# Will this change to a Trainium2 kernel pass its check?

The kernel runs 3 model parts in a row (qformer, siglip, santa) on the 8 cores of one Trainium2 chip. It is written with Tile and Bass and kept as a source tree under src/, which a build step joins into one file. The check builds it, runs it in the instruction-level simulator with the race detector on, and compares the outputs with a reference. The source before the change passes.

## The change

~~~diff
--- a/src/common/order.py
+++ b/src/common/order.py
@@ -1,7 +1,7 @@
 from contextlib import contextmanager
 ENGINES = ("pe", "act", "dve", "pool")
 RING = 8
-LEAVE = 1200
+LEAVE = 2400
 VECTORS = 3
 class Lines:
     def __init__(self, tc):
--- a/src/qformer/layer.py
+++ b/src/qformer/layer.py
@@ -49,7 +49,7 @@
         s.banks([started], *FIRST)
         s.keep([started], plan.x, plan.b_o, kit.consts.eye, kit.consts.ones)
         s.rest(*plan.mem_pairs, plan.memT, plan.w_ck, plan.w_o, kit.consts.zeros)
-    stream.batch("vec2", gate)
+    stream.batch("w_cq", gate)
 THIRD = range(0, 7), range(7, 11)
 THIRD_BANK = 7
 def first_close(kit, plan, wires, stream):
@@ -169,7 +169,7 @@
     wires.post("parts", [scatter(plan.parts[:, :], plan.part[:, :], "R (S r) n -> S (R r) n")])
 def hand_over(kit, plan, wires, stream, next_plan):
     consts = kit.consts
-    stream.batch("w_o c of siglip", kit.lines.opened + 1)
+    stream.batch("w_o b of siglip", kit.lines.opened + 1)
     with section(kit, "fold") as s:
         s.gate(delay=LEAVE)
         weights.bias(s, next_plan, 2, range(weights.FIRST))
--- a/src/santa/layer.py
+++ b/src/santa/layer.py
@@ -1,5 +1,5 @@
 from src.common.exchange import scatter
-from src.common.matmul import pace, touch, warm
+from src.common.matmul import pace, preload, touch, warm
 from src.common.order import section
 from src.santa import attention, close, project
 from src.santa.plan import distances
@@ -9,22 +9,27 @@
         distances(s, plan)
 def columns(kit, plan, wires, pack, received):
     with section(kit, "santa_project") as s:
-        s.early("act", plan.hT[:, 1, :], cols=pack.col("b_a of santa"))
-        s.early("dve", plan.hT)
+        s.early("act", plan.xT[:, 6, :])
+        s.early("dve", plan.xT)
         s.early("dve", plan.sent)
-        joined = project.join(s, plan, 0)
-        project.start(s, plan)
+        biased = project.bias(s, plan, pack, 1, project.KV, range(16))
+        project.keep_bias(s, plan, 7, project.Q)
+        kept = project.keep_bias(s, plan, 1, project.KV, [biased])
+        preload(s, kit.ACT.Exp)
+        added = project.add(s, plan, pack, range(project.EARLY, project.AGAIN))
+        merged = project.scale_kv(s, plan, pack)
         far = attention.start_scores(s, plan)
+        project.start(s, plan, kept)
         pace(s, 1, 3)
-        arrived = project.arrive(s, plan, pack, received)
-        s.wait("pe", joined)
+        arrived = project.arrive(s, plan, received)
+        s.wait("pe", added, merged)
         sent = project.project(s, plan, arrived)
         s.keep([sent], plan.sent)
         s.banks([sent], 2, 3)
-        s.banks([joined], 0)
+        s.banks([kept], 7, 1)
         s.banks([far], 5, 6)
         s.keep([far], plan.own, plan.far)
-        s.rest(received, plan.hT, plan.w, plan.b, pack.cols)
+        s.rest(received, plan.xT, plan.w, plan.w_in, plan.kv_in, plan.b, plan.b_in, pack.cols, pack.thin)
         s.rest(kit.consts.ones)
         s.tail("dve")
     wires.post("qkv", [scatter(plan.received[:, :, :], plan.sent[:, :], "R (S b) n -> S b R n")])
--- a/src/santa/plan.py
+++ b/src/santa/plan.py
@@ -7,10 +7,12 @@
         lay = kit.line_up
         for name, tensor in {
             **lay("a4", {"t_w": bf(128, c.TILES, c.COLS + 2 * c.THIN)}),
+            **lay("a1", {"t_w_in": bf(128, c.ONCE_TILES, c.COLS + 2 * c.THIN), "kv_in": bf(128, c.TILES, 2 * c.THIN),
+                         "t_b_in": bf(1, c.COLS + 2 * c.THIN)}),
             **lay("a3", {"t_k": bf(128, 6, 5, 128), "t_v": bf(128, c.BLOCK, 3, 128)}),
             **lay("act", {"t_kT": bf(128, c.BLOCK, c.KEYS), "t_w_o": bf(128, c.TILES, c.COLS),
                           "w_kv": bf(2 * c.TILES, 128 * c.THIN)}),
-            **lay("kv", {"t_hT": bf(128, c.TILES, c.ROWS), "t_q": bf(128, c.BLOCK, 32), "k_row": bf(c.BLOCK, 128)}),
+            **lay("kv", {"t_xT": bf(128, c.ONCE_TILES, c.ROWS), "t_q": bf(128, c.BLOCK, 32), "k_row": bf(c.BLOCK, 128)}),
             **lay("row", {"t_p": bf(128, 2, c.KEYS), "t_pT": bf(128, 3, c.BLOCK * c.HEADS)}),
             **lay("row", {"far": bf(2, 6, c.KEYS)}, at=7168),
             **lay(
--- a/src/santa/project.py
+++ b/src/santa/project.py
@@ -1,26 +1,58 @@
-from src.common.matmul import affine_col, chain, copy, flips
+from src.common.matmul import ACT, ALU, chain, copy, flips
 from src.santa import config as c
-def start(s, plan):
-    out, n = s.kit.f32(2)[: c.ROWS, : c.COLS + 2 * c.THIN], c.ROWS
-    s.op("pe", (), s.kit.pe.matmul, out, s.kit.consts.ones[:, :n], plan.b[:, :], start=True, stop=False)
+AGAIN = c.TILES - c.ONCE_TILES
+EARLY = 5
+FIRST = 6
+Q, KV = slice(0, c.COLS), slice(c.COLS, c.COLS + 2 * c.THIN)
 def turn_kv(s, plan, bank):
     spots = s.kit.bf16(bank)[:, : 2 * c.THIN * c.TILES].rearrange("p (n i) -> p n i", n=c.THIN)
     return flips(s, [(spots[:, n, :], plan.w_kv[:, n :: c.THIN]) for n in range(c.THIN)])
-def join(s, plan, bank):
-    turned = s.kit.bf16(bank)[:, : 2 * c.THIN * c.TILES].rearrange("p (n i k) -> p k i n", i=2, k=c.TILES)
-    return copy(s, "dve", plan.w[:, :, c.COLS :].rearrange("p k (i n) -> p k i n", i=2), turned)
-def arrive(s, plan, pack, received):
-    grouped = received[:, 0:6, :].rearrange("p R (k r) -> p k R r", k=c.ONCE_TILES)
-    marks = []
-    for t in range(c.TILES):
-        out = plan.hT[:, t, :].rearrange("p (R r) -> p R r", r=16)
-        cols = pack.col("g_a of santa", t), pack.col("b_a of santa", t)
-        engine = ("dve", "act")[t % 2 and t < 13]
-        marks.append(affine_col(s, engine, out, grouped[:, t % c.ONCE_TILES, :, :], *cols))
+def join(s, plan, bank, turned):
+    spots = s.kit.bf16(bank)[:, : 2 * c.THIN * c.TILES].rearrange("p (n i k) -> p k i n", i=2, k=c.TILES)
+    return copy(s, "act", plan.w[:, :, KV].rearrange("p k (i n) -> p k i n", i=2), spots, [turned])
+def gain(pack, t):
+    return pack.col("g_a of santa", t)
+def scale(s, plan, pack):
+    for t in range(EARLY):
+        mark = copy(s, "dve", plan.w_in[:, t, Q], plan.w[:, c.ONCE_TILES + t, Q], scale=gain(pack, c.ONCE_TILES + t))
+    added = add(s, plan, pack, range(EARLY), [mark])
+    for t in (*range(c.ONCE_TILES + EARLY, c.TILES), *range(AGAIN, c.ONCE_TILES)):
+        out, more = plan.w_in[:, t % c.ONCE_TILES, Q], {"scale": gain(pack, t)}
+        scaled = s.op("act", (), s.kit.act.activation, out, plan.w[:, t, Q], ACT.Identity, **more)
+    return added, scaled
+def add(s, plan, pack, tiles, after=()):
+    s.wait("dve", *after)
+    for t in tiles:
+        out = plan.w_in[:, t, Q]
+        mark = s.op("dve", (), s.kit.dve.scalar_tensor_tensor, out, plan.w[:, t, Q], gain(pack, t), out, ALU.mult, ALU.add)
+    return mark
+def scale_kv(s, plan, pack):
+    dve, first = s.kit.dve, pack.spot("g_a of santa", 0).start
+    gains = pack.cols[:, first : first + c.TILES].unsqueeze(2).to_broadcast([128, c.TILES, 2 * c.THIN])
+    scaled = s.op("dve", (), dve.tensor_tensor, plan.kv_in[:, :, :], plan.w[:, :, KV], gains, ALU.mult)
+    parts = plan.kv_in[:, :AGAIN, :], plan.kv_in[:, c.ONCE_TILES :, :]
+    s.op("dve", [scaled], dve.tensor_tensor, plan.w_in[:, :AGAIN, KV], *parts, ALU.add)
+    return copy(s, "dve", plan.w_in[:, AGAIN:, KV], plan.kv_in[:, AGAIN : c.ONCE_TILES, :])
+def bias(s, plan, pack, bank, cols, tiles):
+    out = s.kit.f32(bank)[0:1, cols]
+    if 0 in tiles:
+        chain(s, out, [(s.kit.consts.ones[:, 0:1], plan.b[:, cols])], stop=False)
+    pairs = [(pack.thin_col("b_a of santa", t), plan.w[:, t, cols]) for t in tiles]
+    return chain(s, out, pairs, start=False, stop=c.TILES - 1 in tiles)
+def keep_bias(s, plan, bank, cols, after=()):
+    return copy(s, "act", plan.b_in[:, cols], s.kit.f32(bank)[0:1, cols], after)
+def start(s, plan, kept):
+    out, n = s.kit.f32(2)[: c.ROWS, : KV.stop], c.ROWS
+    s.op("pe", [kept], s.kit.pe.matmul, out, s.kit.consts.ones[:, :n], plan.b_in[:, :], start=True, stop=False)
+def arrive(s, plan, received):
+    grouped, marks = received[:, 0:6, :].rearrange("p R (k r) -> p k R r", k=c.ONCE_TILES), []
+    for engine, tiles in (("dve", slice(0, 2)), ("dve", slice(2, 6)), ("act", slice(6, 9))):
+        out = plan.xT[:, tiles, :].rearrange("p k (R r) -> p k R r", r=16)
+        marks += [copy(s, engine, out, grouped[:, tiles, :, :])] * (tiles.stop - tiles.start)
     return marks
 def project(s, plan, arrived):
-    out = s.kit.f32(2)[: c.ROWS, : c.COLS + 2 * c.THIN]
-    pairs = [(plan.hT[:, t, :], plan.w[:, t, :]) for t in range(c.TILES)]
+    out = s.kit.f32(2)[: c.ROWS, : KV.stop]
+    pairs = [(plan.xT[:, t, :], plan.w_in[:, t, :]) for t in range(c.ONCE_TILES)]
     done = chain(s, out, pairs, start=False, each=arrived)
     return copy(s, "dve", plan.sent[:, :], out, [done])
 
--- a/src/schedule.py
+++ b/src/schedule.py
@@ -32,7 +32,7 @@
         three = SantaPlan(kit, two.end)
         loads = [*qformer_source(kit, one), *siglip_source(kit, two), *santa_source(kit, three)]
         vectors = [*qformer_vectors(kit, one), *siglip_vectors(kit, two), *santa_vectors(kit, two.pack)]
-        stream = Stream(kit, between(loads, vectors, "w_cq"))
+        stream = Stream(kit, between(loads, vectors, "w_co"))
         wires = Exchange(kit, one.posts())
         start(kit, one, two, three)
         stream.batch("w_ck", flight=5)
--- a/src/siglip/layer.py
+++ b/src/siglip/layer.py
@@ -38,7 +38,7 @@
     wires.push("mix3", sends, 8)
 def feed_forward(kit, plan, wires, stream, all_y0):
     rows, sums, banks, spots = (5, 6, 7), (3, 4, 2), (0, 6, 1), (7, 5, 0)
-    stream.batch("w_q of santa", kit.lines.opened + 1)
+    stream.batch("v of santa", kit.lines.opened + 1)
     with section(kit, "siglip_feed_forward") as s:
         s.gate(delay=LEAVE)
         preload(s, kit.ACT.Gelu_apprx_tanh)
@@ -73,27 +73,27 @@
         s.rest(kit.consts.eye, kit.consts.power, kit.consts.eye4, kit.consts.ones, kit.consts.ones4, kit.consts.zeros)
         s.tail("act", "dve")
     wires.post("parts3", [scatter(plan.parts[:, :], plan.part[:, :], "R (S r) n -> S (R r) n")])
-    with section(kit, "behind_parts3") as s:
-        gate = s.gate(delay=LEAVE)
-    stream.batch("v of santa", gate)
 def hand_over(kit, plan, wires, stream, next_plan):
     with section(kit, "siglip_fold") as s:
-        preload(s, kit.ACT.Exp)
         s.early("act", plan.y1)
         s.early("dve", plan.stats.tensors[0], plan.wide, plan.xn3T)
-        weights = project.turn_kv(s, next_plan, 0)
-        pace(s, 2, 1)
+        turned = project.turn_kv(s, next_plan, 0)
+        project.bias(s, next_plan, plan.pack, 7, project.Q, range(project.FIRST))
+        scaled = project.scale(s, next_plan, plan.pack)
+        joined = project.join(s, next_plan, 0, turned)
         summed, seen, rows = fold.rows(s, plan, (3, 4, 2))
         s.keep(summed[2:], plan.parts)
-        pace(s, 5, 1)
+        biased = project.bias(s, next_plan, plan.pack, 7, project.Q, range(project.FIRST, after.TILES))
         done = fold.hand_over(s, plan, 5, after.EPS, seen, rows)
         s.keep([done], plan.xn3T)
         s.keep(rows, plan.y1)
+        s.keep([*scaled, joined], next_plan.w_in, next_plan.w)
         s.banks(rows, 3, 2, 4)
-        s.banks([weights], 0)
+        s.banks([joined], 0)
         s.banks([done], 5)
-        s.rest(plan.y1, plan.wide, next_plan.w_kv, *plan.stats.tensors[:4])
-        s.rest(kit.consts.fold, kit.consts.eye, kit.consts.power)
+        s.banks([biased], 7)
+        s.rest(plan.y1, plan.wide, next_plan.w_kv, *plan.stats.tensors[:4], plan.pack.cols, plan.pack.thin, next_plan.b)
+        s.rest(kit.consts.fold, kit.consts.eye, kit.consts.power, kit.consts.ones)
         s.tail("act", "dve")
     wires.post("xn3", [gather(plan.all_xn3T[:, :, :], plan.xn3T[:, :], "R p n -> S p R n")])
     with section(kit, "siglip_widen") as s:
--- a/src/siglip/loads.py
+++ b/src/siglip/loads.py
@@ -5,11 +5,11 @@
     for i, name in enumerate(("w_q", "w_k", "w_v")):
         _, _, moves = by_threes(name, plan.w_qkv[:, i, :, :], ins["siglip_" + name])
         yield f"{name} of siglip", plan.w_qkv, moves
-    for name, first, end in (("a", 0, 2), ("b", 2, c.EARLY_O)):
+    for name, first, end in (("a", 0, 3), ("b", 3, c.EARLY_O)):
         yield f"w_o {name} of siglip", plan.w_o, mix_rows(plan.w_o[:, first:end, :], ins["siglip_w_o"], first, end)
-    yield "w_o c of siglip", plan.w_thin, thin_rows(kit, plan)
     yield by_threes("w_up a of siglip", plan.w_up, ins["siglip_w_up"], slice(0, c.EARLY_UP))
-    yield "w_o d of siglip", plan.w_o_late, mix_rows(plan.w_o_late[:, :, :], ins["siglip_w_o"], c.EARLY_O, 8)
+    yield "w_o c of siglip", plan.w_o_late, mix_rows(plan.w_o_late[:, :, :], ins["siglip_w_o"], c.EARLY_O, 8)
+    yield "w_o d of siglip", plan.w_thin, thin_rows(kit, plan)
     yield by_threes("w_up b of siglip", plan.w_up, ins["siglip_w_up"], slice(c.EARLY_UP, 3))
     full, n = (c.HIDDEN_TILES - 1) * 128, c.EARLY_DOWN
     tiles = ins["siglip_w_down"][:full, :].rearrange("(k p) n -> p k n", p=128)
~~~

## Review

The diff moves batches, changes load order and adds the tiles w_in, kv_in, b_in and xT. Which definitions, batch calls and placements does src/common/stream.py hold?

~~~text
$ grep -rnE 'def |\.batch\(|line_up|LEAVE|class ' src/common/stream.py
2:class Stream:
3:    def __init__(self, kit, loads):
5:    def batch(self, until, gate=None, flight=RING):
29:def unique(tensors):
31:def small(s, line, queue, loads):
35:def by_rows(name, tensor, src):
37:def by_threes(name, tensor, src, pieces=slice(None)):
41:def by_blocks(name, tensor, src):
43:def row(tensor, src, at=0):
~~~

The grep showed Stream.batch at line 5 of src/common/stream.py, but no batch call and no tile placement, since those lie in other files. The diff moves batch ends such as "w_o b of siglip" and "v of santa": how does batch issue loads, what does it wait for, and how does it count in flight?

~~~text
$ cat -n src/common/stream.py | sed -n '1,50p'
1	from src.common.order import RING, section
2	class Stream:
3	    def __init__(self, kit, loads):
4	        self.kit, self.todo, self.turn = kit, list(loads), 0
5	    def batch(self, until, gate=None, flight=RING):
6	        kit, started = self.kit, []
7	        with section(kit, "stream") as s:
8	            if gate is not None:
9	                kit.sp.wait_ge(kit.lines.gate, gate)
10	            name, vectors = None, {}
11	            while name != until:
12	                name, tensor, parts = self.todo.pop(0)
13	                if name.startswith("vec"):
14	                    vectors.setdefault(name, []).extend(t for t, _, _ in parts)
15	                    for _, dst, src in parts:
16	                        s.mark(name, kit.sp.dma_start(dst, src), 16)
17	                    continue
18	                marks = []
19	                for dst, src in parts:
20	                    line = f"load{self.turn % RING}"
21	                    self.turn += 1
22	                    if len(started) >= flight:
23	                        s.wait("sp", started[-flight])
24	                    started.append(s.mark(line, kit.sp.dma_start(dst, src), 16))
25	                    marks.append(started[-1])
26	                s.keep(marks, tensor)
27	            for line, tensors in vectors.items():
28	                s.keep([(line, s.count[line])], *unique(tensors))
29	def unique(tensors):
30	    return {id(tensor): tensor for tensor in tensors}.values()
31	def small(s, line, queue, loads):
32	    for _, dst, src in loads:
33	        mark = s.mark(line, s.engines[queue].dma_start(dst, src), 16)
34	    s.keep([mark], *unique(tensor for tensor, _, _ in loads))
35	def by_rows(name, tensor, src):
36	    return name, tensor, [(tensor[:, :, :], src.rearrange("(k p) n -> p k n", p=128))]
37	def by_threes(name, tensor, src, pieces=slice(None)):
38	    tiles = tensor[:, :, :].rearrange("p (c j) n -> p c j n", j=3)
39	    rows = src.rearrange("(c p j) n -> p c j n", p=128, j=3)
40	    return name, tensor, [(tiles[:, pieces, :, :], rows[:, pieces, :, :])]
41	def by_blocks(name, tensor, src):
42	    return name, tensor, [(tensor[:, :, :], src.rearrange("(p k) n -> p k n", p=128))]
43	def row(tensor, src, at=0):
44	    rows, n = tensor.shape[0], src.shape[0]
45	    src = src.unsqueeze(0)
46	    return tensor, tensor[:, at : at + n], src if rows == 1 else src.to_broadcast([rows, n])
~~~

The diff reorders the loads of w_o, w_o_late, w_thin and w_up in src/siglip/loads.py: at which regions does src/siglip/plan.py place these tiles?

~~~text
$ cat -n src/siglip/plan.py | sed -n '1,75p'
1	from src.common.arena import BF16, F32
2	from src.common.norm import Stats
3	from src.common.softmax import Soft
4	from src.common.vectors import Pack
5	from src.siglip import config as c
6	class Plan:
7	    def __init__(self, kit, vec_at):
8	        bf = lambda *shape: (list(shape), BF16)
9	        lay = kit.line_up
10	        for name, tensor in {
11	            **lay("a4", {"w_qkv": bf(128, 3, c.TILES, c.COLS), "b_qkv": bf(1, 3 * c.COLS)}),
12	            **lay("a2", {"s_w_o": bf(128, c.EARLY_O, c.DIM), "w_o_late": bf(128, 8 - c.EARLY_O, c.DIM), "w_thin": bf(128, c.DIM)}),
13	            **lay("a1", {"s_w_up": bf(128, c.TILES, c.HIDDEN)}),
14	            **lay("a0", {"w_down_a": bf(128, c.EARLY_DOWN, c.DIM), "w_down_b": bf(128, c.HIDDEN_TILES - c.EARLY_DOWN, c.DIM)}),
15	            **lay(
16	                "act",
17	                {
18	                    "xT": bf(128, c.ONCE_TILES, c.POSITIONS),
19	                    "s_q": bf(c.HEAD, c.HEADS, c.POSITIONS),
20	                    "s_k": bf(c.HEAD, c.HEADS, c.POSITIONS),
21	                    "s_v": bf(128, 2, 3 * c.HEAD),
22	                },
23	            ),
24	            **lay("act", {"w_in": bf(128, 3, c.ONCE_TILES, c.COLS), "b_in": bf(1, 3 * c.COLS)}, at=6144),
25	            **lay("act", {"s_p": bf(128, 4, c.POSITIONS), "s_pT": bf(128, c.HEADS, 2, c.POSITIONS)}, at=16896),
26	            **lay("act", {"hid_rows": bf(128, c.HIDDEN)}),
27	            **lay("kv", {"s_xn": bf(128, c.DIM), "hmT": bf(128, c.TILES, c.HALF), "s_hid": bf(128, c.HIDDEN_TILES, c.HALF)}),
28	            **lay("row", {"x1": bf(128, c.DIM), "wide": bf(16, c.DIM)}),
29	            **lay("wire", {"s_mix_a": bf(128, 2, c.HALF), "s_mix_b": bf(c.THIN, 2, c.HALF), "s_all_a": bf(128, 8, c.HALF),
30	                           "s_all_b": bf(128, c.HALF), "s_part": bf(128, c.DIM), "s_parts": bf(128, c.DIM)}, at=22080),
31	            **lay("wire", {"xn3T": bf(128, 16 * c.TILES), "all_xn3T": bf(128, 8, 16 * c.TILES), "x2_cols": bf(128, 256),
32	                           "y1_wide": bf(16, 2048), "y1": bf(32, c.DIM)}),
33	        }.items():
34	            setattr(self, name.removeprefix("s_"), tensor)
35	        self.all_y1 = kit.nc.dram_tensor("all_y1", [2, 8, 16, c.DIM], BF16)
36	        self.pack = Pack(kit, "pack", vec_at, c.PACKED, c.WIDE)
37	        at = vec_at + Pack.size(sum(c.PACKED.values()), sum(c.WIDE.values()))
38	        vectors = {"s_b_o": bf(1, c.DIM), "s_b_down": bf(1, c.DIM), "s_b_up": bf(1, c.HIDDEN)}
39	        vectors |= {"b_heads": ([c.HEAD, 4], F32), "b_mix_a": ([128, 1], F32), "b_mix_b": ([c.THIN, 1], F32)}
40	        self.b_o, self.b_down, self.b_up, self.b_heads, *self.b_mix = lay("vec", vectors, at).values()
41	        at += 2 * 2 * c.DIM + (2 * c.HIDDEN + 31) // 32 * 32 + 3 * 32
42	        self.soft = Soft(kit, "ss", "vec", at, 128, 4)
43	        self.stats = Stats(kit, "sn", "vec", at + Soft.size(4), 128, 7)
44	        self.end = at + Soft.size(4) + Stats.size(7)
45	    def w_out(self, t):
46	        return self.w_o[:, t, :] if t < c.EARLY_O else self.w_o_late[:, t - c.EARLY_O, :]
47	    def w_down(self, m):
48	        tile = self.w_down_a[:, m, :] if m < c.EARLY_DOWN else self.w_down_b[:, m - c.EARLY_DOWN, :]
49	        return tile[: c.hidden(m), :]
50	    def posts(self, before):
51	        return {
52	            "y0": [before.all_y0[:, :, :]],
53	            "mix3": [self.all_a[:, :, :], self.all_b[:, :]],
54	            "parts3": [self.parts[:, :]],
55	        }
~~~

Lines 5 to 27 of src/common/stream.py show batch waits for the gate where one is given, then issues loads in list order, at most flight back, and tiles share regions: s_w_up lies in a1, as the new t_w_in does, and w_in of siglip in act. In src/siglip/layer.py, from the diff's hunks: which sections read w_up, w_o_late and w_thin, and when does each release them?

~~~text
$ cat -n src/siglip/layer.py | sed -n '1,80p'
1	from src.common.exchange import gather, scatter
2	from src.common.matmul import pace, preload, touch
3	from src.common.mesh import half_mates
4	from src.common.order import LEAVE, section
5	from src.santa import config as after
6	from src.santa import project
7	from src.siglip import attention, close, fold, mlp, weights
8	from src.siglip import config as c
9	def attend(kit, plan, wires, received):
10	    with section(kit, "siglip_attention") as s:
11	        s.early("act", plan.xT[:, 5, :], cols=plan.b_mix[0][:, :])
12	        s.early("dve", plan.xT)
13	        added = weights.add(s, plan)
14	        pace(s, 6, 0)
15	        s.wait("pe", added)
16	        touch(s, 0, plan.w_in[:, 0, 0, :])
17	        q_out, k_out, v_done, scored, gathered = attention.project(s, plan, received)
18	        turned, exps, mixed = attention.attend(s, plan, scored, v_done)
19	        evacuated = attention.finish(s, plan, mixed)
20	        s.keep(evacuated[:1], plan.mix_a)
21	        s.keep(evacuated[1:], plan.mix_b)
22	        for n, bank in ((0, 1), (2, 5), (3, 6)):
23	            s.banks([turned[n]], bank)
24	        s.banks(k_out[1:], 4)
25	        s.banks([evacuated[0]], 2)
26	        s.banks([evacuated[1]], 3)
27	        s.banks([exps[3]], 7, 0)
28	        s.keep([*gathered, *k_out], received)
29	        s.rest(plan.xT, plan.w_in, plan.w_qkv, plan.pack.cols, plan.q, plan.k, plan.v, plan.p, plan.pT)
30	        s.rest(plan.b_heads, *plan.b_mix, *plan.soft.tensors)
31	        s.rest(kit.consts.eye)
32	        s.tail("act", "dve")
33	    def sends(rank):
34	        thin = plan.all_b[rank * c.THIN : (rank + 1) * c.THIN, :]
35	        for t in range(2):
36	            yield half_mates(t), plan.all_a[:, rank, :], plan.mix_a[:, t, :]
37	            yield half_mates(t), thin, plan.mix_b[:, t, :]
38	    wires.push("mix3", sends, 8)
39	def feed_forward(kit, plan, wires, stream, all_y0):
40	    rows, sums, banks, spots = (5, 6, 7), (3, 4, 2), (0, 6, 1), (7, 5, 0)
41	    stream.batch("w_q of santa", kit.lines.opened + 1)
42	    with section(kit, "siglip_feed_forward") as s:
43	        s.gate(delay=LEAVE)
44	        preload(s, kit.ACT.Gelu_apprx_tanh)
45	        close.residual(s, plan, rows, all_y0[:, 0, :], lambda: pace(s, 1, 1))
46	        touch(s, 1, plan.w_thin[:, 0:384])
47	        pace(s, 6, 1)
48	        def fill():
49	            mlp.start(s, plan, sums)
50	            mlp.bias(s, plan, 0, banks[0])
51	            pace(s, 4, 1)
52	        close.first(s, plan, 1)
53	        projected = close.project(s, plan, rows)
54	        kept, normed = close.norm(s, plan, rows, (1, 7, 5), projected, fill)
55	        mlp.bias(s, plan, 1, banks[1])
56	        hid = [mlp.up(s, plan, 0, banks[0], each=normed), mlp.up(s, plan, 1, banks[1])]
57	        mlp.residual(s, plan, sums, kept)
58	        mlp.bias(s, plan, 2, banks[2])
59	        turned = [mlp.turn(s, plan, 0, spots[0], hid[0])]
60	        hid.append(mlp.up(s, plan, 2, banks[2]))
61	        turned.append(mlp.turn(s, plan, 1, spots[1], hid[1]))
62	        for m in range(c.HIDDEN_TILES):
63	            if m == 4:
64	                turned.append(mlp.turn(s, plan, 2, spots[2], hid[2]))
65	            summed = mlp.down(s, plan, m, sums, turned[m // 4])
66	        out = mlp.finish(s, plan, sums, summed)
67	        s.keep(out, plan.part)
68	        for mark, bank in zip(out, sums):
69	            s.banks([mark], bank)
70	        s.banks([*hid, *turned], *banks, *spots)
71	        s.rest(plan.x1, plan.xn, plan.hmT, plan.hid, plan.hid_rows, plan.b_up, plan.all_a, plan.all_b, plan.w_o, plan.w_o_late, plan.w_thin, plan.w_up)
72	        s.rest(plan.w_down_a, plan.w_down_b, all_y0, plan.b_o, plan.b_down, plan.pack.cols, *plan.stats.tensors)
73	        s.rest(kit.consts.eye, kit.consts.power, kit.consts.eye4, kit.consts.ones, kit.consts.ones4, kit.consts.zeros)
74	        s.tail("act", "dve")
75	    wires.post("parts3", [scatter(plan.parts[:, :], plan.part[:, :], "R (S r) n -> S (R r) n")])
76	    with section(kit, "behind_parts3") as s:
77	        gate = s.gate(delay=LEAVE)
78	    stream.batch("v of santa", gate)
79	def hand_over(kit, plan, wires, stream, next_plan):
80	    with section(kit, "siglip_fold") as s:
~~~

The diff changes LEAVE and calls s.gate, s.early, s.keep and s.rest, all from src/common/order.py. What do gate with delay, early, keep, rest and the line counts do exactly?

~~~text
$ cat -n src/common/order.py | sed -n '1,80p'
1	from contextlib import contextmanager
2	ENGINES = ("pe", "act", "dve", "pool")
3	RING = 8
4	LEAVE = 1200
5	VECTORS = 3
6	class Lines:
7	    def __init__(self, tc):
8	        names = [*ENGINES, *(f"load{k}" for k in range(RING)), *(f"vec{k}" for k in range(VECTORS))]
9	        self.semaphores = {name: tc.alloc_semaphore(name) for name in names}
10	        self.gate, self.opened = tc.alloc_semaphore("gate"), 0
11	def whole(tensor):
12	    return tensor[tuple(slice(None) for _ in tensor.shape)]
13	class Section:
14	    def __init__(self, kit, lines, done):
15	        self.kit, self.lines, self.done = kit, lines, done
16	        self.count, self.reached, self.first, self.fixed = {}, {}, None, {}
17	        self.engines = {"pe": kit.pe, "act": kit.act, "dve": kit.dve, "pool": kit.pool, "sp": kit.sp}
18	    def mark(self, line, ins, by=1):
19	        ins.then_inc(self.lines[line], by)
20	        self.count[line] = self.count.get(line, 0) + by
21	        self.first = self.first or (line, self.count[line])
22	        return line, self.count[line]
23	    def wait(self, engine, *marks):
24	        for mark in marks:
25	            line, n = mark
26	            if self.reached.get((engine, line), 0) < n:
27	                self.engines[engine].wait_ge(self.lines[line], n)
28	                self.reached[engine, line] = n
29	    def op(self, engine, after, call, *args, **kwargs):
30	        self.wait(engine, *after)
31	        return self.mark(engine, call(*args, **kwargs))
32	    def early(self, engine, *tensors, cols=None):
33	        for tensor in tensors:
34	            spot = tensor[(slice(0, 1),) * len(tensor.shape)]
35	            if engine == "act":
36	                zeros, more = self.kit.consts.zeros, {} if cols is None else {"bias": cols[0:1, :]}
37	                func = self.kit.ACT.Copy if cols is None else self.kit.ACT.Identity
38	                mark = self.op("act", (), self.kit.act.activation, spot, zeros[0:1, 0:1], func, **more)
39	                self.keep([mark], zeros)
40	            else:
41	                mark = self.op(engine, (), self.engines[engine].memset, spot, 0.0)
42	        self.wait(engine, mark)
43	    def gate(self, *marks, delay=0):
44	        self.wait("pool", *marks)
45	        lines = self.kit.lines
46	        self.kit.pool.nop(**({"cycle_cnt": delay} if delay else {})).then_inc(lines.gate, 1)
47	        lines.opened += 1
48	        return lines.opened
49	    def keep(self, marks, *tensors):
50	        for t in tensors:
51	            if id(t) in self.kit.fixed:
52	                self.fixed[id(t)] = t
53	        for line, n in marks:
54	            more = [whole(t) for t in tensors if id(t) not in self.fixed]
55	            self.done.setdefault((self.lines[line], n), []).extend(more)
56	    def tail(self, *engines):
57	        kit, consts = self.kit, self.kit.consts
58	        for engine in engines:
59	            spot = consts.spill if engine == "act" else consts.blank
60	            if engine == "act":
61	                mark = self.op("act", (), kit.act.activation, spot[0:1, :], consts.zeros[0:1, 0:1], kit.ACT.Copy)
62	                self.keep([mark], consts.zeros)
63	            else:
64	                mark = self.op(engine, (), self.engines[engine].memset, spot[0:1, :], 0.0)
65	            self.keep([mark], spot)
66	    def rest(self, *tensors):
67	        self.keep([*self.count.items()], *tensors)
68	    def banks(self, marks, *numbers):
69	        self.keep(marks, *(self.kit.arena.banks[k] for k in numbers))
70	@contextmanager
71	def section(kit, name):
72	    done = {}
73	    with kit.tc.tile_critical(name=name, done=done):
74	        s = Section(kit, kit.lines.semaphores, done)
75	        yield s
76	        s.rest()
77	        if s.fixed:
78	            line, n = s.first
79	            done.setdefault((s.lines[line], n), []).extend(whole(t) for t in s.fixed.values())
~~~

The diff shows SantaPlan and passes "w_co" to between in src/schedule.py. In which order do start, the three layers and hand_over run, and what does between do with the name?

~~~text
$ cat -n src/schedule.py | sed -n '1,80p'
1	from concourse import mybir
2	from concourse.bass import ds
3	from src.common.arena import Arena
4	from src.common.consts import Consts
5	from src.common.exchange import Exchange
6	from src.common.kit import Kit
7	from src.common.matmul import preload
8	from src.common.order import section
9	from src.common.stream import Stream, small
10	from src.qformer import layer as qformer
11	from src.qformer.loads import early_vectors
12	from src.qformer.loads import late_vectors as qformer_vectors
13	from src.qformer.loads import source as qformer_source
14	from src.qformer.plan import Plan as QformerPlan
15	from src.santa import layer as santa
16	from src.santa.loads import late_vectors as santa_vectors
17	from src.santa.loads import rows as santa_rows
18	from src.santa.loads import source as santa_source
19	from src.santa.plan import Plan as SantaPlan
20	from src.santa.plan import constants as santa_constants
21	from src.siglip import layer as siglip
22	from src.siglip.loads import late_vectors as siglip_vectors
23	from src.siglip.loads import rows as siglip_rows
24	from src.siglip.loads import source as siglip_source
25	from src.siglip.plan import Plan as SiglipPlan
26	def run(tc, ins, outs):
27	    with tc.nc.sbuf_tensor("slab", [128, Arena.total()], mybir.dt.uint8), tc.manual_schedule():
28	        kit = Kit(tc, ins, outs, tc.nc.sbuf_base - Arena.total())
29	        kit.consts = Consts(kit)
30	        one = QformerPlan(kit)
31	        two = SiglipPlan(kit, one.end)
32	        three = SantaPlan(kit, two.end)
33	        loads = [*qformer_source(kit, one), *siglip_source(kit, two), *santa_source(kit, three)]
34	        vectors = [*qformer_vectors(kit, one), *siglip_vectors(kit, two), *santa_vectors(kit, two.pack)]
35	        stream = Stream(kit, between(loads, vectors, "w_cq"))
36	        wires = Exchange(kit, one.posts())
37	        start(kit, one, two, three)
38	        stream.batch("w_ck", flight=5)
39	        qformer.self_attention(kit, one, wires)
40	        qformer.source_rows(kit, one, stream)
41	        qformer.first_close(kit, one, wires, stream)
42	        qformer.cross_start(kit, one, wires)
43	        qformer.cross_attention(kit, one, wires)
44	        plain([*siglip_rows(kit, two), *santa_rows(kit, three)], kit)
45	        qformer.feed_forward(kit, one, wires, stream, two.pack)
46	        qformer.hand_over(kit, one, wires, stream, two)
47	        wires.close()
48	        wires = Exchange(kit, two.posts(one))
49	        qformer.rows_out(kit, one, wires)
50	        siglip.attend(kit, two, wires, one.all_xn0T)
51	        qformer.output(kit, one, wires)
52	        siglip.feed_forward(kit, two, wires, stream, one.all_y0)
53	        santa.prepare(kit, three)
54	        wires.close()
55	        wires = Exchange(kit, three.posts(two))
56	        siglip.hand_over(kit, two, wires, stream, three)
57	        santa.columns(kit, three, wires, two.pack, two.all_xn3T)
58	        siglip.rows_out(kit, two, wires)
59	        santa.attend(kit, three, wires, stream)
60	        siglip.output(kit, two, wires)
61	        santa.finish(kit, three, wires, two.x2_cols)
62	        wires.close()
63	        santa.output(kit, three)
64	def between(loads, vectors, name):
65	    at = [load[0] for load in loads].index(name) + 1
66	    return [*loads[:at], ("vec2", None, vectors), *loads[at:]]
67	def plain(loads, kit):
68	    assert len(loads) == 6
69	    for _, dst, src in loads:
70	        kit.sp.dma_start(dst, src)
71	def start(kit, one, two, three):
72	    with section(kit, "start") as s:
73	        zeros = kit.consts.fill(s)
74	        kit.read_half("dve")
75	        read = s.op("dve", (), kit.dve.memset, three.own32[:, ds(kit.half["dve"], 1)], 0.0)
76	        for line, loads in zip(("vec0", "vec1"), early_vectors(kit, one)):
77	            small(s, line, "act", loads)
78	        built = kit.consts.build(s)
79	        preload(s, kit.ACT.Exp, [zeros])
80	        two.pack.clear(s)
~~~

Line 35 of src/schedule.py puts vec2 into the load list after a named load, and line 41 of src/siglip/layer.py opens the batch before the section holding its gate. gate is a Pool nop, with a cycle count only where a delay such as LEAVE is given; keep, rest and banks attach tiles to counts. Which batches and tile regions exist over src/, and in what order are loads yielded?

~~~text
$ grep -rnE '\.batch\(|lay\("(act|a[0-4]|kv|wire)"|^    "?(yield|for name).*|ARENA|REGION|^(EARLY|HIDDEN|KEYS|COLS|THIN|TILES)\b' src
src/schedule.py:38:        stream.batch("w_ck", flight=5)
src/qformer/config.py:2:TILES = DIM // 128
src/qformer/config.py:7:COLS = HEAD * HEADS
src/qformer/config.py:12:HIDDEN = 768
src/qformer/layer.py:35:KEYS = range(0, 3), range(3, 11)
src/qformer/layer.py:52:    stream.batch("vec2", gate)
src/qformer/layer.py:56:    stream.batch("w_up", kit.lines.opened + 1)
src/qformer/layer.py:80:    for name in ("keys a", "keys b"):
src/qformer/layer.py:131:    stream.batch("w_o a of siglip", kit.lines.opened + 1)
src/qformer/layer.py:172:    stream.batch("w_o c of siglip", kit.lines.opened + 1)
src/qformer/layer.py:203:    stream.batch("w_o d of siglip", gate)
src/qformer/plan.py:30:        wide = list(lay("act", wide, at=3 * c.DIM * 2).values())
src/qformer/plan.py:32:        self.mem_pairs = list(lay("a0", {f"mem{i}": bf(128, 2, c.SOURCE_DIM) for i in range(2)}).values())
src/qformer/plan.py:35:        self.memT, self.w_2, self.v_2 = lay("a1", after).values()
src/qformer/plan.py:45:        self.w_up, self.w_down = lay("a3", {"w_up": bf(128, c.TILES, c.HIDDEN), "w_down": bf(128, c.TILES, c.DIM)}).values()
src/qformer/plan.py:63:        self.rows, self.wide = lay("act", {"rows0": ([32, c.DIM], F32), "wide0": bf(32, c.DIM)}, at=12288).values()
src/qformer/loads.py:10:    yield "x", plan.xs, [(plan.xs[:, :, :], ins["qformer_x"].rearrange("(i p) n -> p i n", p=128))]
src/qformer/loads.py:11:    yield from (load(by_blocks, name) for name in ("w_k", "w_q", "w_v"))
src/qformer/loads.py:12:    yield "w_o", plan.w_o, mix_rows(plan.w_o, ins["qformer_w_o"])
src/qformer/loads.py:14:    yield from ((f"mem{i}", pair, [(pair[:, :, :], source[i])]) for i, pair in enumerate(plan.mem_pairs))
src/qformer/loads.py:15:    yield from (load(by_blocks, name) for name in ("w_ck", "w_cv", "w_cq"))
src/qformer/loads.py:16:    yield "w_co", plan.w_co, mix_rows(plan.w_co, ins["qformer_w_co"])
src/qformer/loads.py:18:    yield "w_up", plan.w_up, [(plan.w_up[:, k, :], up[:, k, :]) for k in range(c.TILES)]
src/qformer/loads.py:19:    yield load(by_rows, "w_down")
src/qformer/loads.py:22:    for name in ("b_up", "b_co", "b_down", "g_m", "b_m", "g_c", "b_c"):
src/santa/config.py:2:TILES = DIM // 128
src/santa/config.py:9:COLS = OWN * HEAD
src/santa/config.py:10:THIN = 16
src/santa/config.py:12:KEYS = PAST + BLOCK
src/santa/layer.py:32:    stream.batch("w_o of santa", kit.lines.opened + 1)
src/santa/plan.py:9:            **lay("a4", {"t_w": bf(128, c.TILES, c.COLS + 2 * c.THIN)}),
src/santa/plan.py:10:            **lay("a3", {"t_k": bf(128, 6, 5, 128), "t_v": bf(128, c.BLOCK, 3, 128)}),
src/santa/plan.py:11:            **lay("act", {"t_kT": bf(128, c.BLOCK, c.KEYS), "t_w_o": bf(128, c.TILES, c.COLS),
src/santa/plan.py:13:            **lay("kv", {"t_hT": bf(128, c.TILES, c.ROWS), "t_q": bf(128, c.BLOCK, 32), "k_row": bf(c.BLOCK, 128)}),
src/santa/loads.py:7:    yield "w_kv of santa", plan.w_kv, [*zip(spots, tiles)]
src/santa/loads.py:8:    yield "w_q of santa", plan.w, [(plan.w[:, :, 0 : c.COLS], ins["santa_w_q"].rearrange("(k p) n -> p k n", p=128))]
src/santa/loads.py:11:    yield "v of santa", plan.v, [(plan.v[:, :, 0:2, :], pairs), (plan.v[0:64, :, 2, :], rest)]
src/santa/loads.py:12:    yield "k of santa", plan.k, [(plan.k[:, :, :, :], k.rearrange("(m i) (p j) e -> (i p) m j e", i=2, j=5))]
src/santa/loads.py:13:    yield by_rows("w_o of santa", plan.w_o, ins["santa_w_o"])
src/santa/loads.py:15:    for name in ("g_a", "b_a"):
(71 lines in all)
~~~

Besides the regions, the vec2 move needs the users of its vectors: line 35 of src/schedule.py named w_cq and the diff names w_co, while the qformer layer hunk batches until w_cq. In src/qformer/layer.py, which sections follow that batch, which tiles do they read, and where is the next batch opened?

~~~text
$ cat -n src/qformer/layer.py | sed -n '25,104p'
25	        s.banks(turned, 4, 0, 5, 3, 7)
26	        s.keep(mixed, plan.mix1)
27	        s.banks([mixed[0]], 6)
28	        s.banks([mixed[1]], 1)
29	        s.keep([marks[2]], plan.xs, plan.x, plan.xqT, plan.xsT, plan.w_q, plan.w_k, plan.w_v)
30	        s.keep([marks[2]], plan.q_a, plan.q_b, plan.k_a, plan.k_b)
31	        s.keep([marks[2]], plan.v, plan.p, plan.pT)
32	        s.rest(plan.cols_self, *plan.soft.tensors, consts.eye, consts.ones)
33	        s.tail("act", "dve")
34	    wires.push("mix1", lambda rank: [(half_mates(rank), plan.all1[:, rank // 2, :], plan.mix1[:, :])], 4)
35	KEYS = range(0, 3), range(3, 11)
36	KEYS_BANK = 2
37	def source_rows(kit, plan, stream):
38	    with section(kit, "source_rows") as s:
39	        started = close.residual(s, FIRST, plan.b_o, plan.x)
40	        touch(s, 3, plan.w_o[:, 5, 0:384])
41	        tiles = (0, 2, "act"), (1, 3, "dve"), (2, 4, "act"), (3, 0, "dve")
42	        out = [source.turn(s, plan, *tiles[0])]
43	        gate = s.gate(("pe", s.count["pe"]))
44	        out += [source.turn(s, plan, m, bank, engine) for m, bank, engine in tiles[1:]]
45	        out += [source.turn_rest(s, plan, m, bank, "dve") for m, bank in ((0, 7), (2, 5))]
46	        part = source.keys(s, plan, KEYS_BANK, KEYS[0], out[:4])
47	        for mark, bank in zip((*out, part), (2, 3, 4, 0, 7, 5, KEYS_BANK)):
48	            s.banks([mark], bank)
49	        s.banks([started], *FIRST)
50	        s.keep([started], plan.x, plan.b_o, kit.consts.eye, kit.consts.ones)
51	        s.rest(*plan.mem_pairs, plan.memT, plan.w_ck, plan.w_o, kit.consts.zeros)
52	    stream.batch("vec2", gate)
53	THIRD = range(0, 7), range(7, 11)
54	THIRD_BANK = 7
55	def first_close(kit, plan, wires, stream):
56	    stream.batch("w_up", kit.lines.opened + 1)
57	    with section(kit, "first_close") as s:
58	        paired = close.pair(s, plan, plan.all1)
59	        s.gate(paired)
60	        projected = close.project(s, plan, FIRST, plan.all1, plan.w_o, paired)
61	        joined, keys = [source.pair_weights(s, plan, half, w, "act") for half, w in enumerate((plan.w_ck, plan.w_cv))], []
62	        def fill():
63	            keys.append(source.keep_keys(s, plan, KEYS_BANK, source.keys(s, plan, KEYS_BANK, KEYS[1])))
64	            source.third_head(s, plan, THIRD_BANK, THIRD[0], joined)
65	        normed = close.norm(s, plan, FIRST, (0, 3), projected, plan.x1T, plan.cols_a, fill)
66	        third = source.keep_third(s, plan, THIRD_BANK, source.third_head(s, plan, THIRD_BANK, THIRD[1]))
67	        s.keep(keys, plan.ck_a)
68	        s.keep(third[:1], plan.ck_b)
69	        s.keep(third[1:], plan.v_2)
70	        s.banks(keys, KEYS_BANK)
71	        s.banks(third[1:], THIRD_BANK)
72	        s.keep([normed[2], normed[5]], plan.x1T)
73	        s.banks([normed[2]], 0)
74	        s.banks([normed[5]], 3)
75	        s.banks([normed[2], normed[5]], *FIRST)
76	        s.keep([paired, *projected], plan.all1)
77	        s.rest(plan.thirds, plan.xn, plan.w_o, plan.w_ck, plan.w_cv, plan.w_2, plan.memT)
78	        s.rest(plan.cols_a, *plan.stats.tensors, kit.consts.eye, kit.consts.power)
79	        s.tail("act", "dve")
80	    for name in ("keys a", "keys b"):
81	        wires.swap(name, source.swap(plan, name))
82	SCORES = (4, 0, 6)
83	VALUES = (2, 3)
84	ASKED, BACK = 3, 7
85	def cross_start(kit, plan, wires):
86	    with section(kit, "cross_start") as s:
87	        s.early("dve", plan.cq_a, plan.cq_b, plan.soft.nb, plan.soft.rc)
88	        asked = cross.queries(s, plan, ASKED)
89	        back = source.turn_back(s, plan, BACK, ())
90	        source.value(s, plan, 0, VALUES[0])
91	        scored = [cross.scores(s, plan, 0, SCORES[0], asked), cross.scores(s, plan, 1, SCORES[1], ())]
92	        first = source.value(s, plan, 1, VALUES[0])
93	        scored.append(cross.scores(s, plan, 2, SCORES[2], [back]))
94	        source.value(s, plan, 2, VALUES[1])
95	        second = source.value(s, plan, 3, VALUES[1])
96	        exps = [cross.soften(s, plan, 0, SCORES[0], scored[0])]
97	        out = [source.keep_values(s, plan, 0, VALUES[0], "act", first)]
98	        out.append(source.keep_values(s, plan, 2, VALUES[1], "act", second))
99	        exps.append(cross.soften(s, plan, 1, SCORES[1], scored[1]))
100	        turned = [cross.turn(s, plan, 0, (4,), cross.spread(s, plan, 0, exps[0]))]
101	        exps.append(cross.soften(s, plan, 2, SCORES[2], scored[2]))
102	        turned.append(cross.turn(s, plan, 1, (5,), cross.spread(s, plan, 1, exps[1])))
103	        turned = [turned[0]("dve"), turned[1]("act")]
104	        turned.append(cross.turn(s, plan, 2, (0, 1), cross.spread(s, plan, 2, exps[2]))("dve", "act"))
~~~

The grep showed seven visible batch sites and t_v of santa in a3, and the layer read showed vec2 can fall behind w_co in the next batch; the santa config was only partly shown. The batch until "v of santa" now precedes the feed-forward. In src/common, how large are a0 to a4, can a tile run over its region, and where are mix_rows, thin_col, copy and chain defined?

~~~text
$ grep -rnE '"a[0-4]"|"act"[:,]|def (line_up|total|mix_rows|thin_col|thin_rows|copy|chain|col|spot|clear|load)|assert|self\.thin|AREAS|SIZES|^(ALU|ACT|EARLY_O|EARLY_UP|EARLY_DOWN|DIM|HIDDEN|ONCE_TILES|HEAD|OWN|BLOCK|PAST)\b|from concourse.*(ACT|Activation)' src/common
src/common/norm.py:4:ALU = mybir.AluOpType
src/common/norm.py:5:ACT = mybir.ActivationFunctionType
src/common/norm.py:35:    if engine == "act":
src/common/norm.py:36:        return s.op("act", after, kit.act.activation, out, in_, ACT.Identity, bias=stats.nm, scale=stats.rs)
src/common/arena.py:6:    "act": 21760,
src/common/arena.py:7:    "a0": 22528,
src/common/arena.py:8:    "a1": 22528,
src/common/arena.py:9:    "a2": 26880,
src/common/arena.py:10:    "a3": 18432,
src/common/arena.py:11:    "a4": 9216,
src/common/arena.py:31:    def total():
src/common/arena.py:38:        assert at % 32 == 0 and at + need <= size, (name, zone, at, need, size)
src/common/arena.py:40:    def line_up(self, zone, items, at=0):
src/common/arena.py:55:        assert any(len(group) == 2 and group[0] == bank for group in BANKS)
src/common/order.py:2:ENGINES = ("pe", "act", "dve", "pool")
src/common/order.py:17:        self.engines = {"pe": kit.pe, "act": kit.act, "dve": kit.dve, "pool": kit.pool, "sp": kit.sp}
src/common/order.py:35:            if engine == "act":
src/common/order.py:38:                mark = self.op("act", (), self.kit.act.activation, spot, zeros[0:1, 0:1], func, **more)
src/common/order.py:60:            if engine == "act":
src/common/order.py:61:                mark = self.op("act", (), kit.act.activation, spot[0:1, :], consts.zeros[0:1, 0:1], kit.ACT.Copy)
src/common/consts.py:3:ALU = mybir.AluOpType
src/common/vectors.py:16:        self.thin = kit.place(f"{name}_thin", "vec", at + 1024 + (4 * count + 31) // 32 * 32, [128, count])
src/common/vectors.py:21:    def load(self, vector, src, row=0, at=0):
src/common/vectors.py:25:    def load_flat(self, vector, src):
src/common/vectors.py:30:    def load_wide(self, vector, src):
src/common/vectors.py:33:    def clear(self, s):
src/common/vectors.py:40:        copy(s, engine, self.thin[:, :], turned, [flipped])
src/common/vectors.py:43:        s.keep([done], self.cols, self.thin)
src/common/vectors.py:45:    def spot(self, vector, k):
src/common/vectors.py:49:    def col(self, vector, k=0, parts=slice(0, 128)):
src/common/vectors.py:51:    def thin_col(self, vector, k):
src/common/vectors.py:52:        return self.thin[:, self.spot(vector, k)]
src/common/matmul.py:2:ALU = mybir.AluOpType
src/common/matmul.py:3:ACT = mybir.ActivationFunctionType
src/common/matmul.py:4:def chain(s, out, pairs, after=(), start=True, stop=True, each=None):
src/common/matmul.py:18:def columns(s, bank, pieces, out, after=()):
src/common/matmul.py:28:    if engine == "act":
src/common/matmul.py:29:        return s.op("act", after, s.kit.act.activation, out, in_, ACT.Identity, bias=col)
src/common/matmul.py:36:    mark = s.op("act", after, s.kit.act.activation, consts.spill[:, :], consts.zeros[:, 0:1], func)
src/common/matmul.py:66:    if engine == "act":
(48 lines in all)
~~~

Line 3 of src/schedule.py imports Arena from src/common/arena.py, which answers where regions lie. What size and start has each of a0 to a4, act and kv, and does line_up check the end of a region?

~~~text
$ cat -n src/common/arena.py | sed -n '1,60p'
1	from concourse import mybir
2	BF16, F32 = mybir.dt.bfloat16, mybir.dt.float32
3	ZONES = {
4	    "const": 4480,
5	    "vec": 29440,
6	    "act": 21760,
7	    "a0": 22528,
8	    "a1": 22528,
9	    "a2": 26880,
10	    "a3": 18432,
11	    "a4": 9216,
12	    "kv": 7168,
13	    "row": 11264,
14	    "wire": 33088,
15	    "out": 4096,
16	}
17	BANKS = ((0, 1), (2,), (3,), (4, 5), (6, 7))
18	class Arena:
19	    def __init__(self, nc, slab):
20	        self.nc, self.base, self.at = nc, slab, {}
21	        offset = 0
22	        for name, size in ZONES.items():
23	            self.at[name] = (offset, size)
24	            offset += size
25	        self.size = offset
26	        self.banks = {}
27	        for group in BANKS:
28	            name = "bank" + "".join(map(str, group))
29	            self.banks |= dict.fromkeys(group, nc.alloc_psum_tensor(name, [128, 512 * len(group)], F32))
30	    @staticmethod
31	    def total():
32	        return sum(ZONES.values())
33	    def place(self, name, zone, at, shape, dtype=BF16):
34	        start, size = self.at[zone]
35	        need = mybir.dt.size(dtype)
36	        for n in shape[1:]:
37	            need *= n
38	        assert at % 32 == 0 and at + need <= size, (name, zone, at, need, size)
39	        return self.nc.alloc_sbuf_tensor_at(name, list(shape), dtype, offset=self.base + start + at)
40	    def line_up(self, zone, items, at=0):
41	        placed = {}
42	        for name, (shape, dtype) in items.items():
43	            placed[name] = self.place(name, zone, at, shape, dtype)
44	            need = mybir.dt.size(dtype)
45	            for n in shape[1:]:
46	                need *= n
47	            at += (need + 31) // 32 * 32
48	        return placed
49	    def f32(self, bank):
50	        first = next(group[0] for group in BANKS if bank in group)
51	        return self.banks[bank][:, (bank - first) * 512 : (bank - first + 1) * 512]
52	    def bf16(self, bank):
53	        return self.f32(bank).bitcast(BF16)
54	    def wide(self, bank):
55	        assert any(len(group) == 2 and group[0] == bank for group in BANKS)
56	        return self.banks[bank][:, :]
~~~

Lines 21 to 24 of src/common/arena.py lay the zones end to end and line 38 asserts each tile's end, so v in a3 cannot reach a2. No definition line of mix_rows was printed. The split of w_o now starts at row tile 3: where are mix_rows, thin_rows and copy defined, what is EARLY_O, and who reads w_thin and w_o?

~~~text
$ grep -rnE 'mix_rows|thin_rows|EARLY_(O|UP|DOWN) =|w_thin|def (copy|kept|half_rows|w_out)|copy\(.*scale=|w_out\(|^(ONCE_TILES|DIM|BLOCK|ROWS|OWN|POSITIONS|EARLY.*) =|HIDDEN = |^(ONCE_TILES|EARLY_O|TILES),' src
src/common/matmul.py:69:def copy(s, engine, out, in_, after=(), scale=None):
src/qformer/config.py:1:DIM = 768
src/qformer/config.py:4:POSITIONS = 256
src/qformer/config.py:9:OWN = 512
src/qformer/config.py:12:HIDDEN = 768
src/qformer/layer.py:8:ROWS = "R p n -> S p R n"
src/qformer/loads.py:12:    yield "w_o", plan.w_o, mix_rows(plan.w_o, ins["qformer_w_o"])
src/qformer/loads.py:16:    yield "w_co", plan.w_co, mix_rows(plan.w_co, ins["qformer_w_co"])
src/qformer/loads.py:24:def mix_rows(dst, src):
src/santa/config.py:1:DIM = 2048
src/santa/config.py:3:ONCE_TILES = 9
src/santa/config.py:4:ROWS = 96
src/santa/config.py:5:BLOCK = ROWS // 8
src/santa/config.py:8:OWN = 2
src/santa/attention.py:34:        q_out = copy(s, "dve", plan.q[:, i::2, 16 * i : 16 * i + 16], by_pair[:, i, :, :], [flipped], scale=c.SCALE)
src/siglip/config.py:1:DIM = 1152
src/siglip/config.py:5:POSITIONS = 256
src/siglip/config.py:10:HIDDEN = 1076
src/siglip/config.py:14:ONCE_TILES = ONCE // 128
src/siglip/config.py:19:EARLY_O = 7
src/siglip/config.py:20:EARLY_UP = 2
src/siglip/config.py:21:EARLY_DOWN = 5
src/siglip/layer.py:46:        touch(s, 1, plan.w_thin[:, 0:384])
src/siglip/layer.py:71:        s.rest(plan.x1, plan.xn, plan.hmT, plan.hid, plan.hid_rows, plan.b_up, plan.all_a, plan.all_b, plan.w_o, plan.w_o_late, plan.w_thin, plan.w_up)
src/siglip/close.py:15:        pairs = [(plan.all_a[:, t, :], plan.w_out(t)[:, at]) for t in range(8)] + [(plan.all_b[:, :], plan.w_thin[:, at])]
src/siglip/plan.py:12:            **lay("a2", {"s_w_o": bf(128, c.EARLY_O, c.DIM), "w_o_late": bf(128, 8 - c.EARLY_O, c.DIM), "w_thin": bf(128, c.DIM)}),
src/siglip/plan.py:45:    def w_out(self, t):
src/siglip/loads.py:9:        yield f"w_o {name} of siglip", plan.w_o, mix_rows(plan.w_o[:, first:end, :], ins["siglip_w_o"], first, end)
src/siglip/loads.py:10:    yield "w_o c of siglip", plan.w_thin, thin_rows(kit, plan)
src/siglip/loads.py:12:    yield "w_o d of siglip", plan.w_o_late, mix_rows(plan.w_o_late[:, :, :], ins["siglip_w_o"], c.EARLY_O, 8)
src/siglip/loads.py:19:def mix_rows(dst, src, first, end):
src/siglip/loads.py:22:def thin_rows(kit, plan):
src/siglip/loads.py:24:    return [(plan.w_thin[r * c.THIN : (r + 1) * c.THIN, :], rows[128:, r, :]) for r in range(8)]
~~~

Line 203 of src/qformer/layer.py opens the batch until "w_o d of siglip", whose contents the diff reorders, and line 172 the one now ending at "w_o b of siglip". Which gate and which sections stand before and after each batch, and does any of them read a siglip weight of the later batch?

~~~text
$ cat -n src/qformer/layer.py | sed -n '128,206p'
128	    wires.push("mix2", lambda rank: [(half_mates(rank), plan.all2[:, rank // 2, :], plan.mix2[:, :])], 4)
129	def feed_forward(kit, plan, wires, stream, pack):
130	    consts, rows, sums, banks, spots = kit.consts, (0, 1), (4, 7), (5, 6), (0, 1)
131	    stream.batch("w_o a of siglip", kit.lines.opened + 1)
132	    with section(kit, "feed_forward") as s:
133	        s.gate(delay=LEAVE)
134	        preload(s, kit.ACT.Gelu_apprx_tanh)
135	        close.residual_turned(s, rows, plan.b_co, plan.x1T)
136	        columns = scalars.second_close(s, plan, 5), pack.turn(s, 2, "dve")
137	        for weights in (plan.w_co, plan.w_up):
138	            touch(s, 3, weights[:, 5, 0:384])
139	        pace(s, 4, 3)
140	        def fill():
141	            mlp.start(s, plan, sums)
142	            for i, bank in enumerate(banks):
143	                mlp.bias(s, plan, i, bank)
144	            pace(s, 4, 3)
145	        paired = close.pair(s, plan, plan.all2)
146	        projected = close.project(s, plan, rows, plan.all2, plan.w_co, paired)
147	        s.keep([paired, *projected], plan.all2)
148	        s.keep(projected, plan.w_co)
149	        s.wait("pe", *columns)
150	        normed = close.norm(s, plan, rows, (2, 3), projected, plan.x2T, plan.cols_c, fill)
151	        hid = [mlp.up(s, plan, i, bank, None if i else normed) for i, bank in enumerate(banks)]
152	        turned = [mlp.turn(s, plan, 0, spots[0], hid[0])]
153	        mlp.residual(s, plan, sums)
154	        turned.append(mlp.turn(s, plan, 1, spots[1], hid[1]))
155	        for m in range(6):
156	            summed = mlp.down(s, plan, m, sums, turned[m // 3])
157	        out = mlp.finish(s, plan, sums, summed)
158	        s.keep(out, plan.part)
159	        s.banks([out[0]], 4)
160	        s.banks([out[1]], 7)
161	        s.banks(hid, *banks)
162	        s.banks(turned, *spots)
163	        s.banks(normed[-1:], 3)
164	        s.rest(plan.x1T, plan.x2T, plan.thirds, plan.xn, plan.w_up, plan.w_down, plan.hid, plan.b_co, plan.b_down)
165	        s.rest(pack.cols, plan.cols_c, *plan.stats.tensors, consts.eye, consts.power, consts.eye4, consts.ones, consts.ones4)
166	        s.keep([summed[1]], plan.hid_rows, plan.b_up)
167	        s.banks(normed[2:3], 2)
168	        s.tail("act", "dve")
169	    wires.post("parts", [scatter(plan.parts[:, :], plan.part[:, :], "R (S r) n -> S (R r) n")])
170	def hand_over(kit, plan, wires, stream, next_plan):
171	    consts = kit.consts
172	    stream.batch("w_o c of siglip", kit.lines.opened + 1)
173	    with section(kit, "fold") as s:
174	        s.gate(delay=LEAVE)
175	        weights.bias(s, next_plan, 2, range(weights.FIRST))
176	        scaled = weights.scale(s, next_plan)
177	        preload(s, kit.ACT.Exp)
178	        s.early("dve", plan.stats.tensors[0], plan.rows, plan.y0, plan.wide, plan.xn0T)
179	        summed, rows = fold.rows(s, plan, (5, 6))
180	        s.keep(summed[1:], plan.parts)
181	        biased = weights.bias(s, next_plan, 2, range(weights.FIRST, after.TILES))
182	        kept = weights.keep_bias(s, next_plan, 2, biased)
183	        pace(s, 3, 1)
184	        turned = weights.turn_bias(s, next_plan, (3, 7, 4), kept)
185	        pace(s, 4, 1)
186	        done = fold.hand_over(s, plan, 0, after.EPS, after.dims, rows)
187	        s.keep([scaled], next_plan.w_in)
188	        s.keep(turned[:1], next_plan.b_heads)
189	        s.keep(turned[1:], *next_plan.b_mix)
190	        s.banks([kept], 2)
191	        for mark, bank in zip(turned, (3, 7, 4)):
192	            s.banks([mark], bank)
193	        s.rest(next_plan.w_qkv, next_plan.b_qkv, next_plan.b_in, next_plan.pack.cols, next_plan.pack.thin, consts.ones)
194	        s.keep(rows, plan.y0)
195	        s.keep([done], plan.xn0T)
196	        s.banks([done], 0, 5, 6)
197	        s.rest(plan.rows, plan.wide, plan.y0, plan.g_m, plan.b_m, *plan.stats.tensors[:4])
198	        s.rest(consts.fold, consts.eye, consts.power)
199	        s.tail("dve")
200	    wires.post("xn0", [gather(plan.all_xn0T[:, :, :], plan.xn0T[:, :], ROWS)])
201	    with section(kit, "behind_xn0") as s:
202	        gate = s.gate(delay=LEAVE)
203	    stream.batch("w_o d of siglip", gate)
204	def rows_out(kit, plan, wires):
205	    def sends(rank):
206	        at, halves = slice(16 * rank, 16 * rank + 16), [plan.y0[16 * t : 16 * t + 16, :] for t in range(2)]
~~~

How chain and copy work is not shown; only their def lines were printed. Zones are disjoint, batches that are given a gate wait for gates held in sections whose first steps need none of the later loads, and folded weights carry marks. Left open are mix_rows, load counts across batches and the copy body. Does the changed kernel pass the check?

## Verdict

1. The change folds g_a and b_a of santa into w_in and b_in, reorders siglip loads, moves vec2 after w_co and santa v before the siglip feed-forward, and doubles LEAVE.
2. Memory: t_w_in, kv_in and t_b_in take over a1 from s_w_up. src/siglip/layer.py line 71 releases w_up before the fold writes. arena.py line 38 asserts each tile's end; v in a3 cannot touch a2.
3. Blocking: Stream.batch waits for a gate when one is given. The feed-forward gate is at line 43, at the section's start, so the longer batch is opened. In first_close the gate waits for paired, from all1 (lines 58 and 59), likely independent of vec2; a reader, pack.turn, comes later (line 136). w_thin now loads in the batch of line 203, before its readers at line 46 and src/siglip/close.py line 15.
4. Marks: keep names added, scaled and joined for w_in; each add in the fold follows the multiply mark; Pe waits for added and merged. kept is the later Act copy, so it covers both parts of b_in. Banks 0, 7 and 1 carry marks.
5. Arithmetic: w_in holds tile t plus tile 9+t for t below 7, and tiles 7 and 8 alone, which matches t % 9 before.
6. Open: load-line counts across batches, mix_rows at row tile 3, the body of copy, and bfloat16 rounding. The heaviest is the load-line counts, whose handling by Tile was not read; the old batches already reuse those lines, which is no proof. The open points are likely harmless.

Forecast: passes.

## The check

~~~text
tile_stack_qformer_siglip_santa.py: 41 modules, 2078 lines
Relative error of output 0 in the simulator: 4.840e-03
Relative error of output 1 in the simulator: 6.041e-03
Relative error of output 2 in the simulator: 6.821e-03
1 passed
~~~

## What the pass rests on

The check passed, with relative errors up to 6.821e-03. In the changed columns, start waits for kept, the Act mark of the b_in copy, yet start_scores stands ahead of it on the same queue or another. Does start_scores wait on an Act mark that would cover kept?

~~~text
$ cat -n src/santa/attention.py | sed -n '1,40p'
1	from src.common.matmul import chain, copy, flips, warm
2	from src.common.softmax import expo, inverse, peak, share
3	from src.santa import config as c
4	LAST = slice(0, c.KEYS - 256)
5	NEW = slice(64, 64 + c.BLOCK)
6	def turn_keys(s, plan, pairs, banks):
7	    turned = []
8	    for m, number in zip(pairs, banks):
9	        bank = s.kit.bf16(number)[:, : 5 * 128]
10	        done = flips(s, [(bank[:, j * 128 : (j + 1) * 128], plan.k[:, m, j, :]) for j in range(5)])
11	        turned.append((m, bank.rearrange("p (j i n) -> p i n j", j=5, i=2), done))
12	    return turned
13	def keep_keys(s, plan, turned, engine):
14	    marks = []
15	    for m, bank, done in turned:
16	        for i in range(2):
17	            out = plan.kT[:, 2 * m + i, : c.PAST].rearrange("p (n j) -> p n j", j=5)
18	            mark = copy(s, engine, out, bank[:, i, :, :], [done])
19	        marks.append(mark)
20	    return marks
21	def spread(s, plan):
22	    kit, thin = s.kit, c.THIN
23	    part = lambda at: plan.received[:, :, c.COLS + at : c.COLS + at + thin]
24	    row = copy(s, "act", plan.k_row[:, :].rearrange("p (R n) -> p R n", R=8), part(0))
25	    values = part(thin).unsqueeze(1).to_broadcast([c.BLOCK, c.BLOCK, 8, thin])
26	    v_out = copy(s, "act", plan.v[NEW, :, 2, :].rearrange("p b (R n) -> p b R n", R=8), values)
27	    heads = kit.bf16(3)[:, : c.HEADS * c.BLOCK]
28	    own = [plan.received[:, g // 2, g % 2 * 128 : g % 2 * 128 + 128] for g in range(c.HEADS)]
29	    flipped = flips(s, [(heads[:, g * c.BLOCK : (g + 1) * c.BLOCK], query) for g, query in enumerate(own)])
30	    turned = kit.bf16(4)[:, : c.BLOCK]
31	    key = flips(s, [(turned, plan.k_row[:, :])], [row])
32	    by_pair = heads.rearrange("p (g m i) -> p i m g", g=c.HEADS, i=2)
33	    for i in range(2):
34	        q_out = copy(s, "dve", plan.q[:, i::2, 16 * i : 16 * i + 16], by_pair[:, i, :, :], [flipped], scale=c.SCALE)
35	    k_out = copy(s, "dve", plan.kT[:, :, c.PAST :], turned.unsqueeze(1).to_broadcast([128, c.BLOCK, c.BLOCK]), [key])
36	    return q_out, k_out, v_out
37	def regions(kit):
38	    return [kit.f32((5, 6)[m // 4])[m % 4 * 32 : m % 4 * 32 + 32, : c.KEYS] for m in range(6)]
39	def start_scores(s, plan):
40	    for m, out in enumerate(regions(s.kit)):
~~~

In the changed src/santa/project.py, is the kept mark in start the wait that orders the Pe read of b_in behind the Act writes?

~~~text
$ cat -n src/santa/project.py | sed -n '1,60p'
1	from src.common.matmul import ACT, ALU, chain, copy, flips
2	from src.santa import config as c
3	AGAIN = c.TILES - c.ONCE_TILES
4	EARLY = 5
5	FIRST = 6
6	Q, KV = slice(0, c.COLS), slice(c.COLS, c.COLS + 2 * c.THIN)
7	def turn_kv(s, plan, bank):
8	    spots = s.kit.bf16(bank)[:, : 2 * c.THIN * c.TILES].rearrange("p (n i) -> p n i", n=c.THIN)
9	    return flips(s, [(spots[:, n, :], plan.w_kv[:, n :: c.THIN]) for n in range(c.THIN)])
10	def join(s, plan, bank, turned):
11	    spots = s.kit.bf16(bank)[:, : 2 * c.THIN * c.TILES].rearrange("p (n i k) -> p k i n", i=2, k=c.TILES)
12	    return copy(s, "act", plan.w[:, :, KV].rearrange("p k (i n) -> p k i n", i=2), spots, [turned])
13	def gain(pack, t):
14	    return pack.col("g_a of santa", t)
15	def scale(s, plan, pack):
16	    for t in range(EARLY):
17	        mark = copy(s, "dve", plan.w_in[:, t, Q], plan.w[:, c.ONCE_TILES + t, Q], scale=gain(pack, c.ONCE_TILES + t))
18	    added = add(s, plan, pack, range(EARLY), [mark])
19	    for t in (*range(c.ONCE_TILES + EARLY, c.TILES), *range(AGAIN, c.ONCE_TILES)):
20	        out, more = plan.w_in[:, t % c.ONCE_TILES, Q], {"scale": gain(pack, t)}
21	        scaled = s.op("act", (), s.kit.act.activation, out, plan.w[:, t, Q], ACT.Identity, **more)
22	    return added, scaled
23	def add(s, plan, pack, tiles, after=()):
24	    s.wait("dve", *after)
25	    for t in tiles:
26	        out = plan.w_in[:, t, Q]
27	        mark = s.op("dve", (), s.kit.dve.scalar_tensor_tensor, out, plan.w[:, t, Q], gain(pack, t), out, ALU.mult, ALU.add)
28	    return mark
29	def scale_kv(s, plan, pack):
30	    dve, first = s.kit.dve, pack.spot("g_a of santa", 0).start
31	    gains = pack.cols[:, first : first + c.TILES].unsqueeze(2).to_broadcast([128, c.TILES, 2 * c.THIN])
32	    scaled = s.op("dve", (), dve.tensor_tensor, plan.kv_in[:, :, :], plan.w[:, :, KV], gains, ALU.mult)
33	    parts = plan.kv_in[:, :AGAIN, :], plan.kv_in[:, c.ONCE_TILES :, :]
34	    s.op("dve", [scaled], dve.tensor_tensor, plan.w_in[:, :AGAIN, KV], *parts, ALU.add)
35	    return copy(s, "dve", plan.w_in[:, AGAIN:, KV], plan.kv_in[:, AGAIN : c.ONCE_TILES, :])
36	def bias(s, plan, pack, bank, cols, tiles):
37	    out = s.kit.f32(bank)[0:1, cols]
38	    if 0 in tiles:
39	        chain(s, out, [(s.kit.consts.ones[:, 0:1], plan.b[:, cols])], stop=False)
40	    pairs = [(pack.thin_col("b_a of santa", t), plan.w[:, t, cols]) for t in tiles]
41	    return chain(s, out, pairs, start=False, stop=c.TILES - 1 in tiles)
42	def keep_bias(s, plan, bank, cols, after=()):
43	    return copy(s, "act", plan.b_in[:, cols], s.kit.f32(bank)[0:1, cols], after)
44	def start(s, plan, kept):
45	    out, n = s.kit.f32(2)[: c.ROWS, : KV.stop], c.ROWS
46	    s.op("pe", [kept], s.kit.pe.matmul, out, s.kit.consts.ones[:, :n], plan.b_in[:, :], start=True, stop=False)
47	def arrive(s, plan, received):
48	    grouped, marks = received[:, 0:6, :].rearrange("p R (k r) -> p k R r", k=c.ONCE_TILES), []
49	    for engine, tiles in (("dve", slice(0, 2)), ("dve", slice(2, 6)), ("act", slice(6, 9))):
50	        out = plan.xT[:, tiles, :].rearrange("p k (R r) -> p k R r", r=16)
51	        marks += [copy(s, engine, out, grouped[:, tiles, :, :])] * (tiles.stop - tiles.start)
52	    return marks
53	def project(s, plan, arrived):
54	    out = s.kit.f32(2)[: c.ROWS, : KV.stop]
55	    pairs = [(plan.xT[:, t, :], plan.w_in[:, t, :]) for t in range(c.ONCE_TILES)]
56	    done = chain(s, out, pairs, start=False, each=arrived)
57	    return copy(s, "dve", plan.sent[:, :], out, [done])
~~~

The bodies of chain, copy and pace were not read before the verdict. Do these helpers add waits of their own that would order the Pe matmul in start after the Act copy, and what marks do they return?

~~~text
$ cat -n src/common/matmul.py | sed -n '1,80p'
1	from concourse import mybir
2	ALU = mybir.AluOpType
3	ACT = mybir.ActivationFunctionType
4	def chain(s, out, pairs, after=(), start=True, stop=True, each=None):
5	    s.wait("pe", *after)
6	    last = len(pairs) - 1
7	    for i, (lhs_t, rhs) in enumerate(pairs):
8	        if each:
9	            s.wait("pe", each[i])
10	        ins = s.kit.pe.matmul(out, lhs_t, rhs, start=start and i == 0, stop=stop and i == last)
11	    return s.mark("pe", ins)
12	def flips(s, moves, after=(), base=0):
13	    s.wait("pe", *after)
14	    for out, in_ in moves:
15	        rows = slice(base, base + in_.shape[0])
16	        ins = s.kit.pe.transpose(out, in_, s.kit.consts.eye[rows, rows])
17	    return s.mark("pe", ins)
18	def columns(s, bank, pieces, out, after=()):
19	    kit = s.kit
20	    s.wait("pe", *after)
21	    for col, first, row in pieces:
22	        spot = kit.f32(bank)[first : first + row.shape[1], col : col + 1]
23	        ins = kit.pe.matmul(spot, row, kit.consts.ones[:, 0:1], start=True, stop=True)
24	    made = s.mark("pe", ins)
25	    parts, n = out.shape
26	    return lambda engine: copy(s, engine, out[:, :], kit.f32(bank)[:parts, :n], [made])
27	def add_col(s, engine, out, in_, col, after=(), scale=None):
28	    if engine == "act":
29	        return s.op("act", after, s.kit.act.activation, out, in_, ACT.Identity, bias=col)
30	    call = s.engines[engine].tensor_scalar
31	    if scale is None:
32	        return s.op(engine, after, call, out, in_, col, None, ALU.add)
33	    return s.op(engine, after, call, out, in_, col, scale, ALU.add, ALU.mult)
34	def preload(s, func, after=()):
35	    consts = s.kit.consts
36	    mark = s.op("act", after, s.kit.act.activation, consts.spill[:, :], consts.zeros[:, 0:1], func)
37	    s.keep([mark], consts.spill)
38	    if s.kit.fixed:
39	        s.keep([mark], consts.zeros)
40	    return mark
41	def warm(s, n, bank):
42	    zeros = s.kit.consts.zeros
43	    for _ in range(n):
44	        ins = s.kit.pe.matmul(s.kit.f32(bank), zeros[:, :128], zeros[:, :], start=True, stop=True)
45	    mark = s.mark("pe", ins)
46	    s.keep([mark], zeros)
47	    return mark
48	def touch(s, bank, weights):
49	    zeros, n = s.kit.consts.zeros, weights.shape[1]
50	    return chain(s, s.kit.f32(bank)[:, :n], [(zeros[:, :128], weights)])
51	PAUSE = 300
52	def pace(s, rounds, bank):
53	    kit, zeros = s.kit, s.kit.consts.zeros
54	    if s.count.get("pe"):
55	        s.wait("pe", ("pe", s.count["pe"]))
56	    kit.pe.nop(cycle_cnt=1)
57	    for k in range(rounds):
58	        ins = kit.pe.matmul(kit.f32(bank), zeros[:, :128], zeros[:, :], start=True, stop=True)
59	        if k < rounds - 1:
60	            kit.pe.nop(cycle_cnt=PAUSE)
61	    paced = s.mark("pe", ins)
62	    s.banks([paced], bank)
63	    s.keep([paced], zeros)
64	    return paced
65	def affine_col(s, engine, out, in_, gain, bias, after=()):
66	    if engine == "act":
67	        return s.op("act", after, s.kit.act.activation, out, in_, ACT.Identity, bias=bias, scale=gain)
68	    return s.op(engine, after, s.engines[engine].tensor_scalar, out, in_, gain, bias, ALU.mult, ALU.add)
69	def copy(s, engine, out, in_, after=(), scale=None):
70	    if scale is not None and engine != "act":
71	        return s.op(engine, after, s.engines[engine].tensor_scalar, out, in_, scale, None, ALU.mult)
72	    if engine == "act":
73	        return s.op("act", after, s.kit.act.activation, out, in_, ACT.Copy, scale=1.0 if scale is None else scale)
74	    return s.op(engine, after, s.engines[engine].tensor_copy, out, in_)
~~~

Lines 39 and 40 of the attention file do not show whether start_scores waits on Act; lines 45 and 46 of the project file show Pe reading b_in behind the mark kept, and copy and chain add no wait of their own. What does the check report when start no longer waits for kept?

The wait on kept at line 46 of src/santa/project.py holds the Pe matmul that reads plan.b_in until Act has copied both parts of the folded bias from banks 7 and 1. Before the change this matmul read plan.b, which a load had filled. Act and Pe run independently, and the copies and the matmul lie in one section. Without the wait nothing seen orders the write of b_in before its read, so the race detector should report it, or the read should find stale bytes of the a1 zone.

~~~diff
--- a/src/santa/project.py
+++ b/src/santa/project.py
@@ -43,7 +43,7 @@
     return copy(s, "act", plan.b_in[:, cols], s.kit.f32(bank)[0:1, cols], after)
 def start(s, plan, kept):
     out, n = s.kit.f32(2)[: c.ROWS, : KV.stop], c.ROWS
-    s.op("pe", [kept], s.kit.pe.matmul, out, s.kit.consts.ones[:, :n], plan.b_in[:, :], start=True, stop=False)
+    s.op("pe", (), s.kit.pe.matmul, out, s.kit.consts.ones[:, :n], plan.b_in[:, :], start=True, stop=False)
 def arrive(s, plan, received):
     grouped, marks = received[:, 0:6, :].rearrange("p R (k r) -> p k R r", k=c.ONCE_TILES), []
     for engine, tiles in (("dve", slice(0, 2)), ("dve", slice(2, 6)), ("act", slice(6, 9))):
~~~

The build should go through and the run should fail with a RaceCondition between the Act write and the Pe read of t_b_in; less likely, the read check reports uninitialized or conflicting bytes there first.

~~~text
tile_stack_qformer_siglip_santa.py: 41 modules, 2078 lines
E   concourse.bass_interp.WorkerRaceCondition: Worker process crashed during simulation: 1 (exit code 1), 2 (exit code 1), 3 (exit code 1), 4 (exit code 1), 5 (exit code 1), 6 (exit code 1), 7 (exit code 1), 8 (exit code 1)
E   Worker 1 raised bass_rust.RaceCondition: Single-core race (core 0)
E   READ(timed_kernel/t_b_in_243) without proper synchronization with prior op WRITE(timed_kernel/t_b_in_243) which is Activation instruction #102, but this READ is only synchronized with Activation instructions through #99.
E   Prior Instruction I-2872 : ACT Activation wait:S[pe]>=221 out=[dt.bfloat16@timed_kernel/t_b_in_243_set:[[288, 1], [1, 256]]] in=[dt.float32@bank67_set+512:[[1024, 1], [1, 256]], 0, 1, 0] func=ActivationFunctionType.Copy  update:S[act]++1 layer=timed_kernel
E   Current Instruction I-2888 :  PE Matmult out=[dt.float32@bank2_set:[[512, 96], [1, 288]]] in=[dt.bfloat16@timed_kernel/t_b_in_243_set:[[288, 1], [1, 288]], dt.bfloat16@timed_kernel/ones_98_set:[[512, 1], [1, 96]]] start_tensor_calc=True stop_tensor_calc=False tile_size=(32, 128) tile_position=(0, 0)  update:S[pe]++1 layer=timed_kernel
E   Prior WRITE AP: PhysicalAccessPattern(ap=[[288, 1], [1, 256]], offset=0, dtype=dt.bfloat16, dynamic_ap_info=None, memref='timed_kernel/t_b_in_243', memsetref='timed_kernel/t_b_in_243_set', shape_register=None, bass_ap=None)
E   Current READ AP: PhysicalAccessPattern(ap=[[288, 1], [1, 288]], offset=0, dtype=dt.bfloat16, dynamic_ap_info=None, memref='timed_kernel/t_b_in_243', memsetref='timed_kernel/t_b_in_243_set', shape_register=None, bass_ap=None)
E   Shadow view of prior WRITE:1457
E   Shadow view of current READ:1515
E   Prior Instruction Traceback:
E     File "test_sim_stack_qformer_siglip_santa.py", line 1161, in test_tile_stack_qformer_siglip_santa
E       _rtest()
E     File "test_sim_stack_qformer_siglip_santa.py", line 867, in test_tile_stack_qformer_siglip_santa
E       _ret = tile_stack_qformer_siglip_santa_kernel(tc, ins, outs)
E     File "src/main.py:6, in tile_stack_qformer_siglip_santa_kernel
E       schedule__run(tc, ins, outs)
E     File "src/schedule.py:57, in schedule__run
E       santa_layer__columns(kit, three, wires, two.pack, two.all_xn3T)
E     File "src/santa/layer.py:16, in santa_layer__columns
E       santa_project__keep_bias(s, plan, 7, santa_project__Q)
E     File "src/santa/project.py:43, in santa_project__keep_bias
E       return common_matmul__copy(s, "act", plan.b_in[:, cols], s.kit.f32(bank)[0:1, cols], after)
E     File "src/common/matmul.py:73, in common_matmul__copy
E       return s.op("act", after, s.kit.act.activation, out, in_, common_matmul__ACT.Copy, scale=1.0 if scale is None else scale)
E     File "src/common/order.py:31, in op
E       return self.mark(engine, call(*args, **kwargs))
E   Current Instruction Traceback:
E     File "test_sim_stack_qformer_siglip_santa.py", line 1161, in test_tile_stack_qformer_siglip_santa
E       _rtest()
E     File "test_sim_stack_qformer_siglip_santa.py", line 867, in test_tile_stack_qformer_siglip_santa
E       _ret = tile_stack_qformer_siglip_santa_kernel(tc, ins, outs)
E     File "src/main.py:6, in tile_stack_qformer_siglip_santa_kernel
E       schedule__run(tc, ins, outs)
E     File "src/schedule.py:57, in schedule__run
E       santa_layer__columns(kit, three, wires, two.pack, two.all_xn3T)
E     File "src/santa/layer.py:22, in santa_layer__columns
E       santa_project__start(s, plan, kept)
E     File "src/santa/project.py:46, in santa_project__start
E       s.op("pe", (), s.kit.pe.matmul, out, s.kit.consts.ones[:, :n], plan.b_in[:, :], start=True, stop=False)
E     File "src/common/order.py:31, in op
E       return self.mark(engine, call(*args, **kwargs))
E   caused by RuntimeError: in instruction I-2888: OpDebugInfo(OpDebugInfoData { op_name: None, tensorizer_id: None, filename: Some("tile_stack_qformer_siglip_santa.py"), lineno: Some(238), bass_funcname: Some("common_order__Section.op"), kernel_name: Some("test_tile_stack_qformer_siglip_santa:timed_kernel"), 
E   (The other workers' errors are in this exception's `raised`, and on stderr.)
1 failed
~~~

## Why

In src/santa/project.py, start reads t_b_in on Pe after keep_bias has written it on Act in two parts, all inside the section santa_project. The wait on kept, the mark of the later Act copy, covers both parts, because both copies raise the semaphore act in turn. The changed kernel passed with it. With that wait removed, all eight workers crashed, and worker 1 reported a RaceCondition: Act instruction #102 wrote t_b_in, while the Pe read was synchronized with Act only through #99. The runs do not isolate the moved loads, LEAVE or the reuse of zone a1.

In santa_project, Pe reads of what Act writes there, parts of hT before the change, parts of xT and b_in after it, held behind a wait on an Act mark; the b_in read without it failed.

Read before the verdict: src/common/stream.py:1-50, src/siglip/plan.py:1-75, src/siglip/layer.py:1-80, src/common/order.py:1-80, src/schedule.py:1-80, src/qformer/layer.py:25-104, src/common/arena.py:1-60, src/qformer/layer.py:128-206.
